# Will this change to a Trainium2 kernel pass its check?

The kernel runs 3 model parts in a row (switch, bloom560, glmedge) on the 8 cores of one Trainium2 chip. It is written with Tile and Bass and kept as a source tree under src/, which a build step joins into one file. The check builds it, runs it in the instruction-level simulator with the race detector on, and compares the outputs with a reference. The source before the change passes.

## The change

~~~diff
--- a/src/bloom560/outproj.py
+++ b/src/bloom560/outproj.py
@@ -22,7 +22,7 @@
     return ticks
 def norm(k, ticks):
     nc, a, pe, v, s, dve, act = k.nc, k.a, k.pe, k.nc.vector, k.nc.scalar, k.dve, k.act
-    warm(k, 3, 8)
+    warm(k, 3, 5)
     for i, (lo, hi) in enumerate(HALVES):
         pe.wait(v, ticks[i])
         last = v.bn_stats(out=a.st2[:, i, :], in_=a.ps[:, lo:hi])
--- a/src/bloom560/sections.py
+++ b/src/bloom560/sections.py
@@ -33,7 +33,7 @@
         glm_front.constants(k)
         touch(k, pe="wqkv2", act="qa2 vt2 v2 p2", dve="k2 qb2 s2 mix2")
         prepare.pad(k)
-        warm(k, 3, 5)
+        warm(k, 3, 9)
         rest(k, "z2t")
         load.load_up(k, (2, 7))
         load.load_row_biases(k)
--- a/src/common/softmax.py
+++ b/src/common/softmax.py
@@ -120,10 +120,10 @@
             if step >= 3:
                 self.mix(step - 3)
             at("mix")
+            if step % 4 == 2 and step >= 6:
+                self.normalize(step - 6, 4)
             if step % 4 == 3 and step >= 7:
-                self.normalize(step - 7, 4)
-            if step % 4 == 0 and step >= 8:
-                self.send(step - 8, 4)
+                self.send(step - 7, 4, on_act=step == n - 1)
         self.exp(n - 1)
         self.turn(n - 2)
         self.copy(n - 2)
@@ -132,7 +132,6 @@
         self.turn(n - 1, slice(1, 2))
         self.copy(n - 1)
         warm(self.k, 1, 1)
-        self.send(n - 8, 4, on_act=True)
         self.mix(n - 2)
         self.normalize(n - 4, 3)
         self.mix(n - 1)
--- a/src/common/stream.py
+++ b/src/common/stream.py
@@ -26,7 +26,7 @@
     for sem, count in tickets:
         engine.wait_ge(sem, count)
 def rest(k, name):
-    k.stream.load(getattr(k.a, name), k.a.first_column(name)[0:1, :], k.ins["bloom560_b_o"][0:1].unsqueeze(0))
+    k.stream.load(getattr(k.a, name), k.a.first_column(name)[64:65, :], k.ins["bloom560_b_o"][0:1].unsqueeze(0))
 def resume(k):
     k.act.wait(k.stream.queue, k.act.n)
     k.dve.wait(k.stream.queue, k.dve.n)
--- a/src/schedule.py
+++ b/src/schedule.py
@@ -10,7 +10,7 @@
     y2 = Blocks(k, [(a.y2_0, a.y2all_0, slice(0, 1024)), (a.y2_1, a.y2all_1, slice(1024, 2048))], k.outs[2])
     with k.tc.manual_schedule():
         switch.attend(k)
-        exchange(k, [(a.got1[:], a.mix1[:])], rearrange=HEADS)
+        exchange(k, [(a.got1a[0:64], a.mix1a[0:64]), (a.got1b[64:128], a.mix1b[64:128])], rearrange=HEADS)
         switch.dispatch(k)
         exchange(k, [(a.sent_in[:], a.sent[:])], rearrange=ROWS, sizes=dict(j=16))
         switch.expert(k)
--- a/src/switch/attention.py
+++ b/src/switch/attention.py
@@ -1,4 +1,4 @@
-import concourse.bass as bass
+from src.common.order import finished
 from src.common.softmax import Units, spread
 from src.switch import qkv
 class Attention(Units):
@@ -32,9 +32,12 @@
             self.k.act.wait(self.k.nc.tensor, self.v1[1])
         super().mix(u)
     def send(self, first, n, on_act=False):
-        for engine, tick in zip((self.k.nc.tensor, self.k.nc.vector, self.k.nc.scalar), (*self.late, self.late[1])):
-            self.k.pool.wait(engine, tick)
+        k = self.k
+        k.pool.wait(k.nc.tensor, self.late)
         super().send(first, n, on_act)
+        if first == 4:
+            finished(k, k.act, "mix1a")
+            finished(k, k.dve, "mix1a")
     def q(self, head, tile):
         return (self.k.a.qb1 if head else self.k.a.qa1)[:, 128 * tile : 128 * tile + 128]
     def bias(self, head, tile, n):
@@ -43,21 +46,10 @@
     def weights(self, p, j):
         return p[:, 512 * (j // 4) + j % 4 : 512 * (j // 4) + 512 : 4]
     def sent(self, g, i, n, turned, on_act):
-        k = self.k
-        if g < 2:
-            return spread(k.a.mix1[0:64, :, 64 * g : 64 * g + 64], i, n, turned)
-        half = k.half_s if on_act else k.half
-        return spread(Shifted(k.a.mix1[64:128, :, :], half * 64), i, n, turned)
+        a = self.k.a
+        return spread(a.mix1a[0:64, :, 64 * g : 64 * g + 64] if g < 2 else a.mix1b[64:128, :, :], i, n, turned)
     def run(self):
         super().run({
             (1, "score"): lambda: self.v(0), (2, "score"): lambda: self.v(1), (3, "score"): self.second_q, (6, "mix"): self.shared_q,
         })
-class Shifted:
-    def __init__(self, tile, at):
-        self.tile, self.at = tile, at
-    def __getitem__(self, key):
-        rows, receivers, columns = key
-        return self.tile[rows, receivers, bass.ds(self.at + columns.start, columns.stop - columns.start)]
-    def rearrange(self, pattern, **sizes):
-        return self.tile[:, :, bass.ds(self.at, 64)].rearrange(pattern, **sizes)
 
--- a/src/switch/outproj.py
+++ b/src/switch/outproj.py
@@ -7,12 +7,17 @@
 def begin(k):
     for lo, hi in WIDE:
         k.nc.tensor.matmul(k.a.ps[:, lo:hi], k.a.ident[:], k.a.xo[:, lo:hi], start=True, stop=False)
-def project(k):
+def project_own(k):
+    for lo, hi in WIDE:
+        for r in range(8):
+            k.nc.tensor.matmul(k.a.ps[:, lo:hi], k.a.got1a[:, r, :], k.a.wo1[:, r, lo:hi], start=False, stop=r == 7)
+def project_shared(k):
     nc, a = k.nc, k.a
     ticks = []
     for lo, hi in WIDE:
         for r in range(8):
-            last = nc.tensor.matmul(a.ps[:, lo:hi], a.got1[:, r, :], a.wo1[:, r, lo:hi], start=False, stop=r == 7)
+            rows = slice(64 * (r % 2), 64 * (r % 2) + 64)
+            last = nc.tensor.matmul(a.ps[rows, lo:hi], a.got1b[64:128, r, :], a.wo1[64:128, r, lo:hi], start=False, stop=r >= 6, skip_group_check=True)
         ticks.append(k.pe(last))
     return ticks
 def select(k, ticks):
@@ -28,7 +33,7 @@
     dve.wait(s, first)
     act.wait(s, act(s.activation(a.rr[:, 1:2], a.rr[:, 1:2], ACTF.Ln, bias=a.rr[:, 0:1])))
     rstd = act(s.activation(a.rr[:, 0:1], a.rr[:, 1:2], ACTF.Exp, scale=-0.5))
-    warm(k, 6, 6)
+    warm(k, 6, 4)
     act.wait(v, rstd)
     act.wait(s, rstd)
     wide = dve(v.tensor_scalar_mul(a.h1[:, 0:512], a.ps[:, 0:512], a.rr[:, 0:1]))
--- a/src/switch/plan.py
+++ b/src/switch/plan.py
@@ -12,7 +12,9 @@
     **stack(A0, ("s1", [2, 1024], F32), ("p1", [2, 1024], BF), ("nat1", [4, 64], BF)),
     **stack(WU2 + 24_576, ("pt1", [2, 1024], BF)),
     **stack(A0 + 45_088, ("qf1", [1024], BF), end=A0 + 48_160),
-    **stack(A0 + 24_576, ("qa1", [1024], BF), ("k1", [1024], BF), ("v1", [8, 2, 65], BF), ("qb1", [512], BF), ("mix1", [8, 128], BF), ("got1", [8, 128], BF)),
+    **stack(A0 + 24_576, ("qa1", [1024], BF), ("k1", [1024], BF), ("v1", [8, 2, 65], BF), ("qb1", [512], BF), ("mix1a", [8, 128], BF), ("got1a", [8, 128], BF)),
+    **stack(A0 + 22_016, ("mix1b", [8, 64], BF)),
+    **stack(A0 + 42_016, ("got1b", [8, 64], BF)),
     **stack(
         A0 + 35_872,
         ("sel", [2, 128], BF), ("comb", [2, 128], BF), ("compact", [2, 256], BF), ("expand", [2, 2, 128], BF),
--- a/src/switch/sections.py
+++ b/src/switch/sections.py
@@ -12,9 +12,9 @@
     with section(
         k, "switch_attention",
         pe="ps ident zeros six x1all h1t w_raw qa1 qb1 k1 p1 pt1 v1 nat1 flip",
-        act="ps x1all junk_s r1 colv h1t qf1 k1 v1 s1 negm1 p1 pt1 mix1",
-        dve="ps counti row16 colv x1all junk_v r1 h1t side k1 qf1 qa1 qb1 bias_a bias_b s1 negm1 pt1 rec1 nat1 mix1",
-        pool=constants.ALL + " w_raw six wext2 v1 mix1",
+        act="ps x1all junk_s r1 colv h1t qf1 k1 v1 s1 negm1 p1 pt1 mix1b",
+        dve="ps counti row16 colv x1all junk_v r1 h1t side k1 qf1 qa1 qb1 bias_a bias_b s1 negm1 pt1 rec1 nat1 mix1b",
+        pool=constants.ALL + " w_raw six wext2 v1 got1a",
     ):
         got_s = columns.load_sixes(k)
         nc.scalar.preload_act_table_set(LN_EXP)
@@ -27,7 +27,7 @@
         got_x |= front.load_x(k, 4, 4)
         got_w |= qkv.load_w(k, qkv.Q, qkv.V)
         k.pid, k.pid_sp = k.find(nc.vector, got_i), k.find(nc.sync, got_i)
-        k.half, k.half_s, k.half_sp = k.pid % 2, k.find(nc.scalar, got_i) % 2, k.pid_sp % 2
+        k.half, k.half_sp = k.pid % 2, k.pid_sp % 2
         got_w = qkv.own_first(k, got_w, k.find(nc.gpsimd, got_i) % 2)
         x = front.Tokens(k, got_x)
         for i in range(4):
@@ -68,7 +68,7 @@
         k.dve.wait(nc.gpsimd, k.dve.n)
         ones = k.pool(nc.gpsimd.memset(a.v1[:, :, :, 64:65], 1.0))
         late = constants.build(k)
-        zeros = k.pool(nc.gpsimd.memset(a.mix1[:], 0.0))
+        k.pool(nc.gpsimd.memset(a.got1a[:], 0.0))
         bloom_load.load_qkv(k, prepare.zero(k))
         bloom_load.load_up(k, (0,))
         keys = [qkv.keys(k, 0, first_k, on_act=True)]
@@ -82,24 +82,25 @@
         for ticket in got_b:
             nc.vector.wait_ge(*ticket)
         k.pool.wait(nc.tensor, got_w[qkv.V])
-        attention.Attention(k, x, ones, {0: [*keys, (k.dve, own)]}, (late, zeros)).run()
+        attention.Attention(k, x, ones, {0: [*keys, (k.dve, own)]}, late).run()
 def dispatch(k):
     a = k.a
     with section(
         k, "switch_dispatch",
-        pe="ps ident selg compact xo got1 wo1 sel h1 zeros below mown owner mine ones split blocks nrowb six eight sloperow",
+        pe="ps ident selg compact xo got1a got1b wo1 sel h1 zeros below mown owner mine ones split blocks nrowb six eight sloperow",
         act="ps zeros junk_s rr h1",
         dve="ps gown mown rank sel pos16 selg gall mall sums mine owner split nrow nrowb cnt row16 val compact count comb expand h1 rr colv ba2 bx2",
     ):
-        rest(k, "mix1")
+        rest(k, "mix1b")
         bloom_load.load_up(k, (1,))
         bloom_load.load_out_projection(k, (0,))
         route.masks(k)
         route.sender(k)
         outproj.begin(k)
         touch(k, pe="wo1", act="sent", dve="h1", bank=6, spare=5)
-        warm(k, 6, 6)
-        outproj.select(k, outproj.project(k))
+        outproj.project_own(k)
+        warm(k, 6, 2)
+        outproj.select(k, outproj.project_shared(k))
         finished(k, k.act, "sent")
         finished(k, k.dve, "sent")
         resume(k)
~~~

## Review

The diff splits mix1 and got1 into mix1a, mix1b, got1a and got1b, and moves the zeroing memset from mix1 to got1a. Which lines in src/ name mix1, got1, finished, rest or the send path, and which of them does the diff leave with an old name?

~~~text
$ grep -rnE 'mix1|got1|def finished|finished\(|def rest|self\.late|def exchange|first_column|k\.half|def touch' src
src/bloom560/sections.py:23:        finished(k, k.dve, "z2t")
src/bloom560/sections.py:60:        finished(k, k.dve, "own3")
src/bloom560/sections.py:62:        finished(k, k.pe, *(f"wu2_{i}" for i in range(8)))
src/bloom560/sections.py:68:        finished(k, k.act, "w3g")
src/bloom560/sections.py:70:        finished(k, k.act, "w3u")
src/bloom560/sections.py:75:        finished(k, k.dve, *"ps st2 mv2 shift2 z3 h3t junk3 r3 strip3 w3g z4".split())
src/switch/sections.py:15:        act="ps x1all junk_s r1 colv h1t qf1 k1 v1 s1 negm1 p1 pt1 mix1",
src/switch/sections.py:16:        dve="ps counti row16 colv x1all junk_v r1 h1t side k1 qf1 qa1 qb1 bias_a bias_b s1 negm1 pt1 rec1 nat1 mix1",
src/switch/sections.py:17:        pool=constants.ALL + " w_raw six wext2 v1 mix1",
src/switch/sections.py:30:        k.half, k.half_s, k.half_sp = k.pid % 2, k.find(nc.scalar, got_i) % 2, k.pid_sp % 2
src/switch/sections.py:71:        zeros = k.pool(nc.gpsimd.memset(a.mix1[:], 0.0))
src/switch/sections.py:90:        pe="ps ident selg compact xo got1 wo1 sel h1 zeros below mown owner mine ones split blocks nrowb six eight sloperow",
src/switch/sections.py:94:        rest(k, "mix1")
src/switch/sections.py:103:        finished(k, k.act, "sent")
src/switch/sections.py:104:        finished(k, k.dve, "sent")
src/switch/plan.py:15:    **stack(A0 + 24_576, ("qa1", [1024], BF), ("k1", [1024], BF), ("v1", [8, 2, 65], BF), ("qb1", [512], BF), ("mix1", [8, 128], BF), ("got1", [8, 128], BF)),
src/switch/outproj.py:15:            last = nc.tensor.matmul(a.ps[:, lo:hi], a.got1[:, r, :], a.wo1[:, r, lo:hi], start=False, stop=r == 7)
src/switch/attention.py:9:        self.late, self.v1 = late, {}
src/switch/attention.py:35:        for engine, tick in zip((self.k.nc.tensor, self.k.nc.vector, self.k.nc.scalar), (*self.late, self.late[1])):
src/switch/attention.py:48:            return spread(k.a.mix1[0:64, :, 64 * g : 64 * g + 64], i, n, turned)
src/switch/attention.py:49:        half = k.half_s if on_act else k.half
src/switch/attention.py:50:        return spread(Shifted(k.a.mix1[64:128, :, :], half * 64), i, n, turned)
src/switch/load.py:7:        st.load(a.bias_a, a.bias_a[:], src(pb, k.half_sp * (2 * 2047), (1, 128), (1, 1920))),
src/switch/load.py:8:        st.load(a.bias_b, a.bias_b[:], src(pb, 2047 + 512 - k.half_sp * 512, (1, 128), (1, 1408))),
src/switch/qkv.py:42:    return k.dve(k.nc.vector.tensor_scalar_mul(k.a.qb1[:], k.a.qf1[:, bass.ds(k.half * 512, 512)], k.a.side[:, 1:2]))
src/schedule.py:13:        exchange(k, [(a.got1[:], a.mix1[:])], rearrange=HEADS)
src/common/warm.py:6:def touch(k, pe="", act="", dve="", bank=7, spare=6):
src/common/warm.py:7:    nc, column = k.nc, k.a.first_column
src/common/arena.py:26:    def first_column(self, name):
src/common/stream.py:28:def rest(k, name):
src/common/stream.py:29:    k.stream.load(getattr(k.a, name), k.a.first_column(name)[0:1, :], k.ins["bloom560_b_o"][0:1].unsqueeze(0))
src/common/order.py:16:def finished(k, counter, *names):
src/common/exchange.py:5:def exchange(k, parts, then=None, moves=(), **pattern):
src/glmedge/sections.py:24:        finished(k, k.act, "y2_0")
src/glmedge/sections.py:25:        finished(k, k.dve, "y2_0")
src/glmedge/mlp.py:71:            finished(k, k.act, "part3_0")
src/glmedge/mlp.py:72:            finished(k, k.dve, "part3_0")
src/glmedge/front.py:18:    finished(k, dve, "y1b")
src/glmedge/front.py:27:    finished(k, dve, "y1b")
~~~

The grep listed the old names in src/switch/plan.py, sections.py, outproj.py, attention.py and in src/schedule.py; the diff renames each of them. Placement comes first, because mix1b and got1b get new offsets. Which tiles does src/switch/plan.py put at A0 + 22_016 and A0 + 42_016, and what surrounds them?

~~~text
$ cat -n src/switch/plan.py | sed -n '1,60p'
1	from src.common.arena import A0, BF, F32, I32, WD2, WU2, stack
2	from src.switch.config import SLOTS
3	E0 = WD2
4	N0 = WU2 + 37_376
5	PLAN = {
6	    **stack(E0, ("w_e_gate", [6, 1536], BF), ("w_e_up", [6, 1536], BF), ("w_e_down", [12, 768], BF), end=WU2),
7	    **stack(N0, ("w_raw", [3, 6, 192], BF), ("six", [1032], BF), ("eight", [1024], BF), end=N0 + 11_520),
8	    **stack(N0 + 11_520, ("wo1", [8, 768], BF), end=WU2 + 65_536),
9	    **stack(WU2 + 28_672, ("xo", [768], BF)),
10	    **stack(WU2 + 30_720, ("bias_a", [1920], BF), ("bias_b", [1408], BF), end=N0),
11	    **stack(A0, ("x1all", [8, 768], BF), ("h1t", [6, 1024], BF)),
12	    **stack(A0, ("s1", [2, 1024], F32), ("p1", [2, 1024], BF), ("nat1", [4, 64], BF)),
13	    **stack(WU2 + 24_576, ("pt1", [2, 1024], BF)),
14	    **stack(A0 + 45_088, ("qf1", [1024], BF), end=A0 + 48_160),
15	    **stack(A0 + 24_576, ("qa1", [1024], BF), ("k1", [1024], BF), ("v1", [8, 2, 65], BF), ("qb1", [512], BF), ("mix1", [8, 128], BF), ("got1", [8, 128], BF)),
16	    **stack(
17	        A0 + 35_872,
18	        ("sel", [2, 128], BF), ("comb", [2, 128], BF), ("compact", [2, 256], BF), ("expand", [2, 2, 128], BF),
19	        ("sent_in", [2, 768], BF), ("back_in", [2, 768], BF),
20	    ),
21	    **stack(WU2 + 21_504, ("junk_v", [768], BF), ("junk_s", [768], BF)),
22	    **stack(
23	        A0,
24	        ("h1", [768], BF), ("sent", [2, 768], BF), ("hc", [6, SLOTS], BF), ("hid1", [12, 192], BF), ("eo", [2, 768], BF),
25	        ("back", [2, 768], BF), ("relu1", [2, SLOTS], F32), end=A0 + 22_016,
26	    ),
27	    **stack(
28	        A0 + 48_160,
29	        ("r1", [8], F32), ("negm1", [12], F32), ("rec1", [4], F32), ("rr", [2], F32), end=A0 + 48_640,
30	    ),
31	}
32	FALLBACK = stack(
33	    A0 + 18_912,
34	    ("ft", [6, 128], BF), ("facc", [768], F32), ("fw", [2, 6, 128], BF), ("fd", [768], BF), ("frelu", [128], F32),
35	    ("fhid", [128], BF), ("fgate", [1], F32), ("fterm", [2, 768], BF), end=A0 + 35_872,
36	)
37	ROUTE = stack(
38	    WU2 + 61_184,
39	    ("count", [256], F32),
40	    ("pos16", [2, 16], F32),
41	    ("row16", [2], F32),
42	    ("counti", [256], I32),
43	    ("gown", [8], BF), ("gall", [8, 8], BF), ("mown", [8], BF), ("mall", [8, 8], BF), ("sums", [8], F32), ("mine", [8], BF), ("owner", [8, 16], BF), ("split", [8, 8], BF),
44	    ("rank", [8], F32), ("val", [2, 2], F32), ("nrow", [2], F32), ("nrowb", [2], BF), ("cnt", [64], F32), ("selg", [2, 128], BF), ("ncmax", [12], F32), ("flag", [2], I32), end=WU2 + 65_536,
45	)
~~~

The plan shows qa1, k1, v1, qb1, mix1 and got1 ending at A0 + 35_872. h1t spans A0 + 12_288 to A0 + 24_576, so mix1b at A0 + 22_016 lies inside it; got1b at A0 + 42_016 is where back_in begins after sel, comb, compact, expand and sent_in. Which lines of src/ use h1t, back_in, k.pool and constants.build?

~~~text
$ grep -rnE 'h1t\b|back_in|k\.pool|constants\.build|def build|A0 \+|stack\(A0|pool\.wait|nc\.gpsimd' src
src/bloom560/sections.py:14:        pe="ps comb back_in ident z2 zeros vrows vquads wraw2 ba2 wext2 bx2",
src/bloom560/plan.py:13:        ("vt2", [1024], BF), ("v2", [8, 2, 65], BF), ("nat2", [4, 64], BF), end=A0 + 22_016,
src/bloom560/plan.py:15:    **stack(A0 + 22_016, ("zall2_0", [8, 6, 64], BF), ("zall2_1", [8, 6, 64], BF), ("mix2", [8, 128], BF), ("got2", [8, 128], BF)),
src/bloom560/plan.py:16:    **stack(A0 + 22_016, ("hid2", [32, 128], BF), ("h3t", [8, 128], BF), ("z3", [1024], BF)),
src/bloom560/plan.py:17:    **stack(A0 + 38_944, ("y1b", [1024], BF), ("brow2", [2, 1024], BF), end=A0 + 45_088),
src/bloom560/plan.py:19:        A0 + 47_136,
src/bloom560/plan.py:20:        ("colv", [70], F32), ("ba2", [6], BF), ("bx2", [6], BF), ("negm2", [16], F32), ("rec2", [8], F32), ("bias2", [4], F32), ("st2", [4, 6], F32), ("mv2", [2], F32), ("shift2", [1], F32), end=A0 + 48_160,
src/bloom560/prepare.py:6:    a, g = k.a, k.nc.gpsimd
src/bloom560/prepare.py:7:    return k.pool(g.memset(a.wext2[:, :, 4:6, :], 0.0))
src/bloom560/prepare.py:15:    a, g, v, s, pool, dve, act = k.a, k.nc.gpsimd, k.nc.vector, k.nc.scalar, k.pool, k.dve, k.act
src/bloom560/prepare.py:17:    pool.wait(v, pool(g.iota(ints, pattern=[[1, 1024]], base=-896, channel_multiplier=-1)))
src/bloom560/load.py:3:    k.pool.wait(k.nc.sync, zeros)
src/switch/experts.py:46:    k.pool.wait(nc.tensor, zeros)
src/switch/sections.py:14:        pe="ps ident zeros six x1all h1t w_raw qa1 qb1 k1 p1 pt1 v1 nat1 flip",
src/switch/sections.py:15:        act="ps x1all junk_s r1 colv h1t qf1 k1 v1 s1 negm1 p1 pt1 mix1",
src/switch/sections.py:16:        dve="ps counti row16 colv x1all junk_v r1 h1t side k1 qf1 qa1 qb1 bias_a bias_b s1 negm1 pt1 rec1 nat1 mix1",
src/switch/sections.py:22:        k.pool.wait(nc.tensor, first)
src/switch/sections.py:31:        got_w = qkv.own_first(k, got_w, k.find(nc.gpsimd, got_i) % 2)
src/switch/sections.py:56:        k.pool.wait(nc.tensor, got_w[qkv.K])
src/switch/sections.py:58:        k.pool.wait(nc.tensor, got_w[qkv.Q])
src/switch/sections.py:68:        k.dve.wait(nc.gpsimd, k.dve.n)
src/switch/sections.py:69:        ones = k.pool(nc.gpsimd.memset(a.v1[:, :, :, 64:65], 1.0))
src/switch/sections.py:70:        late = constants.build(k)
src/switch/sections.py:71:        zeros = k.pool(nc.gpsimd.memset(a.mix1[:], 0.0))
src/switch/sections.py:79:        k.pool.wait(nc.vector, first)
src/switch/sections.py:84:        k.pool.wait(nc.tensor, got_w[qkv.V])
src/switch/sections.py:122:        tail = k.pool(nc.gpsimd.memset(a.hid1[:, :, experts.SLOTS :], 0.0))
src/switch/front.py:54:            out, in_, g = a.h1t[:, c, 512 * n : 512 * n + 512], a.bank(TURNED[b], dtype=BF)[:, 512 * (c % 2) :][:, 0:512], six(a, "switch_g_a", c)
src/switch/plan.py:11:    **stack(A0, ("x1all", [8, 768], BF), ("h1t", [6, 1024], BF)),
src/switch/plan.py:12:    **stack(A0, ("s1", [2, 1024], F32), ("p1", [2, 1024], BF), ("nat1", [4, 64], BF)),
src/switch/plan.py:14:    **stack(A0 + 45_088, ("qf1", [1024], BF), end=A0 + 48_160),
src/switch/plan.py:15:    **stack(A0 + 24_576, ("qa1", [1024], BF), ("k1", [1024], BF), ("v1", [8, 2, 65], BF), ("qb1", [512], BF), ("mix1", [8, 128], BF), ("got1", [8, 128], BF)),
src/switch/plan.py:17:        A0 + 35_872,
src/switch/plan.py:19:        ("sent_in", [2, 768], BF), ("back_in", [2, 768], BF),
src/switch/plan.py:25:        ("back", [2, 768], BF), ("relu1", [2, SLOTS], F32), end=A0 + 22_016,
src/switch/plan.py:28:        A0 + 48_160,
src/switch/plan.py:29:        ("r1", [8], F32), ("negm1", [12], F32), ("rec1", [4], F32), ("rr", [2], F32), end=A0 + 48_640,
src/switch/plan.py:33:    A0 + 18_912,
src/switch/plan.py:35:    ("fhid", [128], BF), ("fgate", [1], F32), ("fterm", [2, 768], BF), end=A0 + 35_872,
src/switch/attention.py:36:            self.k.pool.wait(engine, tick)
(72 lines in all)
~~~

The offsets place mix1b over h1t's blocks 4 and 5, and got1b inside back_in and, by the printed plan, inside brow2 of bloom560. The memset tick that earlier fed self.late is dropped by the diff. What do src/switch/sections.py lines 10 to 89 order around the memset and the attention run?

~~~text
$ cat -n src/switch/sections.py | sed -n '10,89p'
10	def attend(k):
11	    nc, a = k.nc, k.a
12	    with section(
13	        k, "switch_attention",
14	        pe="ps ident zeros six x1all h1t w_raw qa1 qb1 k1 p1 pt1 v1 nat1 flip",
15	        act="ps x1all junk_s r1 colv h1t qf1 k1 v1 s1 negm1 p1 pt1 mix1",
16	        dve="ps counti row16 colv x1all junk_v r1 h1t side k1 qf1 qa1 qb1 bias_a bias_b s1 negm1 pt1 rec1 nat1 mix1",
17	        pool=constants.ALL + " w_raw six wext2 v1 mix1",
18	    ):
19	        got_s = columns.load_sixes(k)
20	        nc.scalar.preload_act_table_set(LN_EXP)
21	        first = constants.begin(k)
22	        k.pool.wait(nc.tensor, first)
23	        warm(k, 3, 12)
24	        got_i = k.load_index()
25	        got_x = front.load_x(k, 0, 2) | front.load_x(k, 2, 2)
26	        got_w = qkv.load_w(k, qkv.K)
27	        got_x |= front.load_x(k, 4, 4)
28	        got_w |= qkv.load_w(k, qkv.Q, qkv.V)
29	        k.pid, k.pid_sp = k.find(nc.vector, got_i), k.find(nc.sync, got_i)
30	        k.half, k.half_s, k.half_sp = k.pid % 2, k.find(nc.scalar, got_i) % 2, k.pid_sp % 2
31	        got_w = qkv.own_first(k, got_w, k.find(nc.gpsimd, got_i) % 2)
32	        x = front.Tokens(k, got_x)
33	        for i in range(4):
34	            x.square(i)
35	            if i % 2:
36	                x.rstd(i // 2)
37	        nc.tensor.wait_ge(*got_s)
38	        sixes = columns.turn_sixes(k, a.bank(1))
39	        for i in range(4):
40	            x.scale(i)
41	            if i % 2:
42	                x.turn(i // 2)
43	        gain = columns.copy_sixes(k, a.bank(1), sixes)
44	        warm(k, 3, 5)
45	        got_b = load.load_bias(k)
46	        load.load_out_projection(k)
47	        load.load_own_tokens(k)
48	        route.load_gates(k)
49	        load.load_expert(k, "gate")
50	        columns.load_rest(k)
51	        load.load_expert(k, "up")
52	        for engine in (nc.scalar, nc.vector):
53	            k.dve.wait(engine, gain)
54	        for b in (1, 0, 2):
55	            x.out(0, b)
56	        k.pool.wait(nc.tensor, got_w[qkv.K])
57	        first_k = qkv.project(k, qkv.K, 0, x)
58	        k.pool.wait(nc.tensor, got_w[qkv.Q])
59	        first_q = qkv.project(k, qkv.Q, 0, x)
60	        for i in range(4, 8):
61	            x.square(i)
62	        x.rstd(2)
63	        x.rstd(3)
64	        for i in range(4, 8):
65	            x.scale(i)
66	            if i % 2:
67	                x.turn(i // 2)
68	        k.dve.wait(nc.gpsimd, k.dve.n)
69	        ones = k.pool(nc.gpsimd.memset(a.v1[:, :, :, 64:65], 1.0))
70	        late = constants.build(k)
71	        zeros = k.pool(nc.gpsimd.memset(a.mix1[:], 0.0))
72	        bloom_load.load_qkv(k, prepare.zero(k))
73	        bloom_load.load_up(k, (0,))
74	        keys = [qkv.keys(k, 0, first_k, on_act=True)]
75	        queries = qkv.queries(k, 0, first_q, on_act=True)
76	        for b in range(3):
77	            x.out(1, b)
78	        second_k = qkv.project(k, qkv.K, 1, x)
79	        k.pool.wait(nc.vector, first)
80	        own = qkv.own(k, 0, queries)
81	        keys.append(qkv.keys(k, 1, second_k, on_act=True))
82	        for ticket in got_b:
83	            nc.vector.wait_ge(*ticket)
84	        k.pool.wait(nc.tensor, got_w[qkv.V])
85	        attention.Attention(k, x, ones, {0: [*keys, (k.dve, own)]}, (late, zeros)).run()
86	def dispatch(k):
87	    a = k.a
88	    with section(
89	        k, "switch_dispatch",
~~~

The diff also reorders the software pipeline, since it moves normalize and send to earlier steps. In which order do src/common/softmax.py lines 66 to 145 run score, turn, mix, normalize and send, and which counters do their waits use?

~~~text
$ cat -n src/common/softmax.py | sed -n '66,145p'
66	        on_dve = u in self.on_dve or u == self.last
67	        eng, c, copy = (nc.vector, k.dve, nc.vector.tensor_copy) if on_dve else (nc.scalar, k.act, nc.scalar.copy)
68	        for i, lo, hi, bank in self.halves(u):
69	            self.wait(eng, "turn", u, i)
70	            if u >= 2 and not i:
71	                self.wait(eng, "mix", u - 2)
72	            self.t["copy", u, i] = c, c(copy(self.pt[:, u % 2, 128 * lo : 128 * hi], k.a.bank(bank, dtype=BF)[:, 0 : 128 * (hi - lo)]))
73	    def mix(self, u):
74	        k, nc, (bank, place), taken = self.k, self.k.nc, self.mixed(u), COLUMNS[self.units[u][0]]
75	        if u % 4 == 0 and u >= 8:
76	            self.wait(nc.tensor, "sent", u - 8)
77	        if u == self.last:
78	            self.wait(nc.tensor, "sent", u - 7)
79	        out, v, n = k.a.bank(bank)[:, 128 * place : 128 * place + 65], self.values[:].rearrange("p j h e -> p j (h e)"), self.units[u][2] // 128
80	        for i, lo, hi, _ in self.halves(u):
81	            self.wait(nc.tensor, "copy", u, i)
82	            for j in range(lo, hi):
83	                last = nc.tensor.matmul(out, self.pt[:, u % 2, 128 * j : 128 * j + 128], v[:, j, taken], start=j == 0, stop=j == n - 1)
84	        self.t["mix", u] = k.pe, k.pe(last)
85	    def places(self, first, n):
86	        lo = min(self.mixed(u)[1] for u in range(first, first + n))
87	        return slice(lo, lo + n)
88	    def normalize(self, first, n):
89	        k, v, at = self.k, self.k.nc.vector, self.places(first, n)
90	        out = k.a.bank(self.mixed(first)[0]).rearrange("p (u e) -> p u e", u=4)[:, at, :]
91	        self.wait(v, "mix", first + n - 1)
92	        k.dve.wait(v, k.dve(v.reciprocal(self.rec[:, at], out[:, :, 64])))
93	        self.t["nat", first] = k.dve, k.dve(v.tensor_tensor(self.nat[:, at, :], out[:, :, 0:64], self.rec[:, at].unsqueeze(2).broadcast_to([128, n, 64]), op=ALU.mult))
94	    def send(self, first, n, on_act=False):
95	        k, nc, at, head = self.k, self.k.nc, self.places(first, n), self.units[first][0]
96	        self.wait(nc.tensor, "nat", first)
97	        turned = k.a.bank(self.mixed(first)[0], dtype=BF)[0:64, 0:512]
98	        for u in range(at.start, at.stop):
99	            last = nc.tensor.transpose(turned[:, 128 * u : 128 * u + 128], self.nat[:, u, :], self.back[:])
100	        eng, c = (nc.scalar, k.act) if on_act else (nc.vector, k.dve)
101	        k.pe.wait(eng, k.pe(last))
102	        for out, in_ in self.sent(first // 4, at.start, n, turned[:, 128 * at.start : 128 * at.stop], on_act):
103	            last = self.deliver(eng, head, out, in_, on_act)
104	        self.t["sent", first] = c, c(last)
105	    def deliver(self, eng, head, out, in_, on_act):
106	        return eng.copy(out, in_) if on_act else eng.tensor_copy(out, in_)
107	    def run(self, beside):
108	        n = self.last + 1
109	        for step in range(n):
110	            at = lambda place: beside[step, place]() if (step, place) in beside else None
111	            self.score(step)
112	            self.maximum(step)
113	            if step >= 1:
114	                self.exp(step - 1)
115	            at("score")
116	            if step >= 2:
117	                self.turn(step - 2)
118	                self.copy(step - 2)
119	            at("turn")
120	            if step >= 3:
121	                self.mix(step - 3)
122	            at("mix")
123	            if step % 4 == 3 and step >= 7:
124	                self.normalize(step - 7, 4)
125	            if step % 4 == 0 and step >= 8:
126	                self.send(step - 8, 4)
127	        self.exp(n - 1)
128	        self.turn(n - 2)
129	        self.copy(n - 2)
130	        self.turn(n - 1, slice(0, 1))
131	        self.mix(n - 3)
132	        self.turn(n - 1, slice(1, 2))
133	        self.copy(n - 1)
134	        warm(self.k, 1, 1)
135	        self.send(n - 8, 4, on_act=True)
136	        self.mix(n - 2)
137	        self.normalize(n - 4, 3)
138	        self.mix(n - 1)
139	        self.send(n - 4, 3, on_act=True)
140	        self.normalize(n - 1, 1)
141	        self.send(n - 1, 1)
142	        warm(self.k, 1, 5)
~~~

Sections.py shows late from constants.build and the memset tick after it; the diff of softmax.py moves send(0) into step 7 and send(4) into step 11, with mix(8) ahead of send(4); as send(0) comes at step 7, the sent(0) wait at step 11 finds nothing missing. Which lines of src/common/constants.py wait on Pool's or DVE's ticks before build?

~~~text
$ grep -rnE . src/common/constants.py
1:from src.common.arena import BF, C0, F32, I32, stack
2:from src.common.columns import NT
3:from src.common.kernel import ALU
4:PLAN = stack(
5:    C0,
6:    ("vrows", [128], BF), ("vquads", [512], BF),
7:    ("cols", [NT], F32),
8:    ("index", [1], I32), ("sloperow", [2], BF),
9:    ("ident", [128], BF),
10:    ("flip", [128], BF),
11:    ("below", [128], BF),
12:    ("blocks", [128], BF),
13:    ("ones", [128], BF),
14:    ("zeros", [512], BF),
15:    ("same16", [16], BF),
16:    ("side", [2], F32),
17:)
18:ALL = "side ident flip below blocks ones zeros count pos16 counti row16 same16 owner"
19:def ramp(k, tile, fill, compare, pattern, base=0, step=1):
20:    return k.nc.gpsimd.affine_select(out=tile, in_=tile, pattern=pattern, compare_op=compare, fill=fill, base=base, channel_multiplier=step)
21:def begin(k):
22:    a, g, pool = k.a, k.nc.gpsimd, k.pool
23:    numbers(k, pool(g.iota(a.counti[:, 252:253], pattern=[[0, 1]], base=0, channel_multiplier=1)))
24:    g.memset(a.zeros[:], 0.0)
25:    g.memset(a.six[:, 1024:], 0.0)
26:    g.memset(a.ones[:], 1.0)
27:    g.memset(a.side[:], 1.0)
28:    pool.wait(g, pool(g.memset(a.ident[:], 0.0)))
29:    ramp(k, a.ident[:], 1.0, ALU.not_equal, [[-1, 128]])
30:    for i in range(2):
31:        base, step = (-64, 1) if i else (63, -1)
32:        last = ramp(k, a.side[:, i : i + 1], 0.0, ALU.is_ge, [[0, 1]], base=base, step=step)
33:    return pool(last)
34:def numbers(k, counted):
35:    a, v, dve = k.a, k.nc.vector, k.dve
36:    k.pool.wait(v, counted)
37:    v.tensor_scalar(a.counti[:, 253:254], a.counti[:, 252:253], 15, None, op0=ALU.bitwise_and)
38:    dve.wait(v, dve(v.tensor_scalar(a.counti[:, 254:255], a.counti[:, 252:253], 2, 7, op0=ALU.logical_shift_right, op1=ALU.bitwise_and)))
39:    dve(v.tensor_copy(a.row16[:, 0:2], a.counti[:, 253:255]))
40:def build(k):
(55 lines in all)
~~~

The grep printed 40 of 55 lines and stopped at def build on line 40, so late's return was not shown. Lines 34 to 39 have DVE writing counti and row16 during begin. What does build in src/common/constants.py lines 40 to 55 issue, and which tick does it return as late for the wait that send keeps on nc.tensor?

~~~text
$ cat -n src/common/constants.py | sed -n '40,55p'
40	def build(k):
41	    a, g, pool = k.a, k.nc.gpsimd, k.pool
42	    g.memset(a.flip[:], 0.0)
43	    g.memset(a.below[:], 0.0)
44	    pool.wait(g, pool(g.memset(a.blocks[:], 0.0)))
45	    ramp(k, a.flip[:], 1.0, ALU.not_equal, [[1, 128]], base=-127)
46	    ramp(k, a.below[:], 1.0, ALU.is_ge, [[-1, 128]])
47	    ramp(k, a.blocks[:], 0.0625, ALU.is_ge, [[-16, 8], [0, 16]])
48	    g.iota(a.counti[:, 0:192], pattern=[[1, 192]], base=0, channel_multiplier=0)
49	    pool.wait(g, pool(g.iota(a.counti[:, 192:256], pattern=[[1, 64]], base=128, channel_multiplier=0)))
50	    pool.wait(g, pool(g.tensor_copy(a.count[:], a.counti[:])))
51	    pool.wait(g, pool(g.iota(a.counti[:, 0:32], pattern=[[16, 2], [1, 16]], base=0, channel_multiplier=0)))
52	    pool.wait(g, pool(g.tensor_copy(a.pos16[:].rearrange("p a j -> p (a j)"), a.counti[:, 0:32])))
53	    g.tensor_scalar(a.same16[:], a.count[:, 0:16], a.row16[:, 0:1], None, op0=ALU.is_equal)
54	    pool.wait(g, pool(g.tensor_scalar(a.owner[:], a.count[:, 0:8].unsqueeze(2).broadcast_to([128, 8, 16]), a.row16[:, 1:2], None, op0=ALU.is_equal)))
55	    return pool(g.tensor_scalar(a.row16[:, 1:2], a.row16[:, 0:1], 16.0, None, op0=ALU.add))
~~~

Line 55 returns as late the Pool tick of the row16 write, and send keeps only a tensor wait on it; the got1a memset comes after it, and no printed wait names that memset's own tick. The diff imports finished from src.common.order. How do src/common/order.py's finished and any section code there turn the pool=got1a and mix1a names into waits?

~~~text
$ cat -n src/common/order.py | sed -n '1,70p'
1	from contextlib import contextmanager
2	class Counter:
3	    def __init__(self, tc, name, engine):
4	        self.sem, self.engine, self.n = tc.alloc_semaphore(name), engine, 0
5	        self.seen = {}
6	    def __call__(self, ins, by=1):
7	        ins.then_inc(self.sem, by)
8	        self.n += by
9	        return self.n
10	    def wait(self, engine, tick):
11	        if tick > self.seen.get(engine, 0):
12	            engine.wait_ge(self.sem, tick)
13	            self.seen[engine] = tick
14	    def reset(self):
15	        self.n, self.seen = 0, {}
16	def finished(k, counter, *names):
17	    k.early.setdefault((counter.sem, counter.n), []).extend(getattr(k.a, x)[:] for x in names)
18	@contextmanager
19	def section(k, name, **uses):
20	    counters = dict(pe=k.pe, act=k.act, dve=k.dve, pool=k.pool)
21	    for c in counters.values():
22	        c.reset()
23	    k.stream.reset()
24	    k.early, done = {}, {}
25	    with k.tc.tile_critical(name=name, done=done):
26	        yield
27	        for which, names in uses.items():
28	            c = counters[which]
29	            assert c.n, (name, which)
30	            done.setdefault((c.sem, c.n), []).extend(getattr(k.a, x)[:] for x in names.split())
31	        for key, tensors in (*k.early.items(), *k.stream.done.items()):
32	            done.setdefault(key, []).extend(tensors)
~~~

The got1a memset's ordering with the incoming DMA turns on the exchange that the diff calls with two parts. Which counts does src/common/exchange.py wait for, and how does it treat each part?

~~~text
$ cat -n src/common/exchange.py | sed -n '1,70p'
1	from concourse import mybir
2	from concourse.replica_groups import get_cc_xor_peer_info
3	from src.common.arena import BF
4	from src.common.kernel import CORES
5	def exchange(k, parts, then=None, moves=(), **pattern):
6	    n, sent = len(parts), k.nc.gpsimd.remote_dma_broadcast_local_sem_inc * len(parts)
7	    outs = [out for out, _ in parts] + [every for _, every, _ in moves]
8	    with k.tc.collective(replica_groups=CORES, shared_outs=outs, sems=n + 1 + len(moves)) as cc:
9	        for (out, in_), sem in zip(parts, cc.sems):
10	            inc = cc.remote_dma_broadcast_einops(out, in_, remote_sem=sem, local_sem=cc.sems[n], **pattern)
11	            cc.wait_inc(sem, inc, acquire=[out])
12	        cc.wait_inc(cc.sems[n], sent, acquire_for_writing=[in_ for _, in_ in parts], block_collective=True)
13	        if then:
14	            then()
15	            send_to_rank0(k, cc, moves, cc.sems[n + 1 :])
16	def on_rank0(k, work):
17	    for arm in k.tc.SwitchCoreId([mybir.EngineType.SP], n=128):
18	        if arm.logical % 8 == 0:
19	            work()
20	def to_rank0(k, moves):
21	    with k.tc.collective(replica_groups=CORES, shared_outs=[every for _, every, _ in moves], sems=len(moves), stream=moves[0][0].tensor.name) as cc:
22	        send_to_rank0(k, cc, moves, cc.sems, barrier=True)
23	def send_to_rank0(k, cc, moves, sems, barrier=False):
24	    for arm in k.tc.SwitchCoreId([mybir.EngineType.Pool], n=128):
25	        rank = arm.logical % 8
26	        if rank:
27	            peer = get_cc_xor_peer_info(arm.logical, rank, node_id_4=arm.node_id_4)
28	            route = dict(pid=peer.peer_pid, routing_id=peer.peer_routing_id, dma_engine_mask=peer.peer_dma_mask)
29	            for (part, _, place), sem in zip(moves, sems):
30	                cc.remote_dma(place(rank), part, remote_sem=sem, **route)
31	            continue
32	        if barrier:
33	            cc.wait_entry_barrier(synchronizes=[])
34	        masks = [get_cc_xor_peer_info(arm.logical ^ r, r, node_id_4=arm.node_id_4).peer_dma_mask for r in range(1, 8)]
35	        for (_, every, _), sem in zip(moves, sems):
36	            cc.wait_inc(sem, sum(mask.bit_count() for mask in masks), acquire=[every])
37	class Rows:
38	    def __init__(self, k, tile, out):
39	        self.k, self.tile = k, tile
40	        self.every = k.nc.dram_tensor(f"{tile.name}_all", [8, 128, tile.shape[1]], BF)
41	        self.rows = out[:, :].rearrange("(b r j) f -> b r j f", b=4, r=8)
42	    def own(self):
43	        self.k.nc.sync.dma_start(out=self.rows[:, 0, :, :], in_=self.tile[:])
44	    def send(self):
45	        to_rank0(self.k, [(self.tile[:], self.every[:, :, :], lambda rank: self.every[rank, :, :])])
46	    def store(self):
47	        pieces = lambda rows: rows.rearrange("r j f -> r (j f)").rearrange("r (c e) -> c r e", e=2048)
48	        for b in range(4):
49	            self.k.nc.sync.dma_start(out=pieces(self.rows[b, 1:, :, :]), in_=pieces(self.every[1:, 32 * b : 32 * b + 32, :]))
50	class Blocks:
51	    def __init__(self, k, tiles, out):
52	        self.k, self.tiles, self.out = k, tiles, out
53	    def own(self):
54	        for tile, _, cols in self.tiles:
55	            self.k.nc.scalar.dma_start(out=self.out[0:16, cols], in_=tile[0:16, :])
56	    def moves(self):
57	        place = lambda every: lambda rank: every[16 * rank : 16 * rank + 16, :]
58	        return [(tile[0:16, :], every[:, :], place(every)) for tile, every, _ in self.tiles]
59	    def store(self):
60	        for _, every, cols in self.tiles:
61	            self.k.nc.sync.dma_start(out=self.out[16:, cols], in_=every[16:, :])
~~~

Order.py releases each tile passed to finished at the counter value held when finished is called, and each tile in the section's lists at the counter value held when the body ends; exchange.py names each received part in a wait on a semaphore of its own, and the sources of all parts in one shared wait. The first normalize now runs at step 6, right after shared_q, and the first send at step 7; second_q stays at step 3, before both. In src/switch/attention.py, how many units exist, and at which steps do second_q and shared_q run?

~~~text
$ cat -n src/switch/attention.py | sed -n '1,64p'
1	import concourse.bass as bass
2	from src.common.softmax import Units, spread
3	from src.switch import qkv
4	class Attention(Units):
5	    units = [(0, i, 1024) for i in range(8)] + [(1, i, 1024) for i in range(4)]
6	    on_dve = (1, 3, 5, 7, 9)
7	    def __init__(self, k, tokens, ones, ready, late):
8	        super().__init__(k)
9	        self.late, self.v1 = late, {}
10	        a = k.a
11	        self.key, self.values = a.k1, a.v1
12	        self.s, self.p, self.pt, self.nat, self.negm, self.rec, self.back = a.s1, a.p1, a.pt1, a.nat1, a.negm1, a.rec1, a.flip
13	        self.tokens, self.ones, self.ready = tokens, ones, ready
14	    def v(self, n):
15	        self.v1[n] = qkv.values(self.k, n, qkv.project_v(self.k, n, self.tokens, range(4)), self.ones)
16	    def second_q(self):
17	        k = self.k
18	        tick = qkv.queries(k, 1, qkv.project(k, qkv.Q, 1, self.tokens), on_act=False)
19	        self.ready[4] = [(k.dve, qkv.own(k, 1, tick))]
20	    def shared_q(self):
21	        self.ready[8] = [(self.k.dve, qkv.shared(self.k))]
22	    def score(self, u):
23	        for counter, tick in self.ready.get(u, ()):
24	            counter.wait(self.k.nc.tensor, tick)
25	        super().score(u)
26	    def turn(self, u, *only):
27	        if u < 2:
28	            self.k.act.wait(self.k.nc.tensor, self.v1[u])
29	        super().turn(u, *only)
30	    def mix(self, u):
31	        if u == 0:
32	            self.k.act.wait(self.k.nc.tensor, self.v1[1])
33	        super().mix(u)
34	    def send(self, first, n, on_act=False):
35	        for engine, tick in zip((self.k.nc.tensor, self.k.nc.vector, self.k.nc.scalar), (*self.late, self.late[1])):
36	            self.k.pool.wait(engine, tick)
37	        super().send(first, n, on_act)
38	    def q(self, head, tile):
39	        return (self.k.a.qb1 if head else self.k.a.qa1)[:, 128 * tile : 128 * tile + 128]
40	    def bias(self, head, tile, n):
41	        table, at = (self.k.a.bias_b, 128 * (3 - tile)) if head else (self.k.a.bias_a, 128 * (7 - tile))
42	        return table[:, at : at + n]
43	    def weights(self, p, j):
44	        return p[:, 512 * (j // 4) + j % 4 : 512 * (j // 4) + 512 : 4]
45	    def sent(self, g, i, n, turned, on_act):
46	        k = self.k
47	        if g < 2:
48	            return spread(k.a.mix1[0:64, :, 64 * g : 64 * g + 64], i, n, turned)
49	        half = k.half_s if on_act else k.half
50	        return spread(Shifted(k.a.mix1[64:128, :, :], half * 64), i, n, turned)
51	    def run(self):
52	        super().run({
53	            (1, "score"): lambda: self.v(0), (2, "score"): lambda: self.v(1), (3, "score"): self.second_q, (6, "mix"): self.shared_q,
54	        })
55	class Shifted:
56	    def __init__(self, tile, at):
57	        self.tile, self.at = tile, at
58	    def __getitem__(self, key):
59	        rows, receivers, columns = key
60	        return self.tile[rows, receivers, bass.ds(self.at + columns.start, columns.stop - columns.start)]
61	    def rearrange(self, pattern, **sizes):
62	        return self.tile[:, :, bass.ds(self.at, 64)].rearrange(pattern, **sizes)
~~~

Attention.py line 5 gives 12 units, so step 11 is the last, on_act holds there and first == 4 falls at step 11; second_q ends at step 3. The shared Units loop also moves for bloom560. Which src/ lines subclass Units, place work beside a step, override send or deliver, use skip_group_check, or define HEADS?

~~~text
$ grep -rnE '\(Units\)|units = |on_dve = |def (send|sent|deliver|score|mixed|first_column|spread)\b|"(mix|score|turn)"\)|skip_group_check|HEADS|def (shared|own)\(|exchange\(k|self\.(late|back)|z2t|row16' src
src/bloom560/sections.py:15:        act="ps zeros y0b mv2 z2t",
src/bloom560/sections.py:18:        touch(k, pe="comb", act="z2t", dve="y0b z2")
src/bloom560/sections.py:23:        finished(k, k.dve, "z2t")
src/bloom560/sections.py:37:        rest(k, "z2t")
src/bloom560/mlp.py:35:            last = nc.tensor.matmul(a.ps[:, lo:hi], a.hid2[:, m, :], w[:, m % 4, lo:hi], start=False, stop=m == FT - 1, skip_group_check=True)
src/bloom560/front.py:28:        out = a.z2t[:, :, 3 * i : 3 * i + 3, :].rearrange("p c k j -> p k c j")
src/bloom560/plan.py:12:        ("y0b", [768], BF), ("z2", [768], BF), ("z2t", [2, 6, 64], BF), ("qa2", [1024], BF), ("qb2", [1024], BF), ("k2", [1024], BF),
src/bloom560/outproj.py:8:    return k.nc.tensor.matmul(k.a.ps[:, lo : lo + 512], k.a.ones[0:1, :], k.a.brow2[0:1, i, lo : lo + 512], start=start, stop=False, skip_group_check=True)
src/bloom560/outproj.py:14:        nc.tensor.matmul(a.ps[:, lo:hi], a.ident[:], a.y0b[:, at : at + hi - lo], start=False, stop=False, skip_group_check=True)
src/bloom560/outproj.py:20:            last = nc.tensor.matmul(a.ps[:, lo:hi], a.got2[:, r, :], a.wo2[:, r, lo:hi], start=False, stop=r == 7, skip_group_check=True)
src/bloom560/attention.py:3:class Attention(Units):
src/bloom560/attention.py:5:    units = [(h, i, 128 * i + 128) for h, tiles in order for i in tiles]
src/bloom560/attention.py:6:    on_dve = (1, 3, 5, 7, 9, 13)
src/bloom560/attention.py:11:        self.s, self.p, self.pt, self.nat, self.negm, self.rec, self.back = a.s2, a.p2, a.pt2, a.nat2, a.negm2, a.rec2, a.ident
src/bloom560/attention.py:16:    def score(self, u):
src/bloom560/attention.py:36:    def sent(self, g, i, n, turned, on_act):
src/bloom560/attention.py:47:        (1, "score"): lambda: (one.project(V, second), one.take(V)),
src/bloom560/attention.py:48:        (2, "score"): lambda: two.project(K, first), (2, "turn"): one.turn,
src/bloom560/attention.py:49:        (3, "score"): lambda: (two.project(K, second), two.take(K)),
src/bloom560/attention.py:50:        (3, "mix"): lambda: two.project(Q, first, one.ticks[Q]),
src/bloom560/attention.py:51:        (4, "turn"): lambda: two.project(Q, second), (5, "score"): lambda: two.take(Q),
src/bloom560/attention.py:52:        (5, "turn"): lambda: two.project(V, first, two.ticks[K]),
src/bloom560/attention.py:53:        (6, "turn"): lambda: two.project(V, second), (7, "score"): lambda: two.take(V),
src/bloom560/attention.py:54:        (8, "score"): two.turn,
src/switch/fallback.py:36:            nc.tensor.matmul(a.ps[:, lo:hi], a.ident[:], a.fterm[:, i, lo:hi], start=False, stop=i == 1, skip_group_check=True)
src/switch/sections.py:16:        dve="ps counti row16 colv x1all junk_v r1 h1t side k1 qf1 qa1 qb1 bias_a bias_b s1 negm1 pt1 rec1 nat1 mix1",
src/switch/sections.py:92:        dve="ps gown mown rank sel pos16 selg gall mall sums mine owner split nrow nrowb cnt row16 val compact count comb expand h1 rr colv ba2 bx2",
src/switch/route.py:48:    v.tensor_scalar(a.val[:, 0, :], a.row16[:], a.nrow[:, 0:1], None, op0=ALU.is_lt)
src/switch/route.py:49:    dve.wait(v, dve(v.tensor_scalar(a.val[:, 1, :], a.row16[:], a.nrow[:, 1:2], 1.0, op0=ALU.add, op1=ALU.add)))
src/switch/plan.py:41:    ("row16", [2], F32),
src/switch/attention.py:4:class Attention(Units):
src/switch/attention.py:5:    units = [(0, i, 1024) for i in range(8)] + [(1, i, 1024) for i in range(4)]
src/switch/attention.py:6:    on_dve = (1, 3, 5, 7, 9)
src/switch/attention.py:9:        self.late, self.v1 = late, {}
src/switch/attention.py:12:        self.s, self.p, self.pt, self.nat, self.negm, self.rec, self.back = a.s1, a.p1, a.pt1, a.nat1, a.negm1, a.rec1, a.flip
src/switch/attention.py:22:    def score(self, u):
src/switch/attention.py:34:    def send(self, first, n, on_act=False):
src/switch/attention.py:35:        for engine, tick in zip((self.k.nc.tensor, self.k.nc.vector, self.k.nc.scalar), (*self.late, self.late[1])):
src/switch/attention.py:45:    def sent(self, g, i, n, turned, on_act):
src/switch/attention.py:53:            (1, "score"): lambda: self.v(0), (2, "score"): lambda: self.v(1), (3, "score"): self.second_q, (6, "mix"): self.shared_q,
(72 lines in all)
~~~

skip_group_check is already passed in bloom560 and fallback matmuls; HEADS was not among the printed lines. Project_shared contracts rows 64 to 127 into output rows 0 to 63 or 64 to 127, and the exchange sends 64-row parts. Which lines in lib/concourse restrict matmul tile positions, or part rows in remote_dma_broadcast_einops?

~~~text
$ grep -rnE 'def remote_dma_broadcast_einops|remote_dma_broadcast_local_sem_inc|tile_position.*(==|not in|assert| in |%|=)|assert.*(base_partition|num_partitions|start_partition|partition_size)|skip_group_check:|if not skip_group_check' lib/concourse
(library or docs, not printed)
~~~

The grep listed skip_group_check and tile_position in the stubs, but no printed line limits the tile positions. It also pointed to lib/concourse/bass.py line 945, a start-partition assertion whose function was not shown, so refusal of a part at row 64 stays open. Open too are HEADS and the library's handling of partial acquires. Does the changed kernel pass, as the ordering lines that were read suggest?

## Verdict

1. The change splits mix1 and got1 by rows, sends and normalizes earlier, and zeroes got1a instead of mix1.
2. Memory: mix1b (A0 + 22_016, 8*64*2 = 1_024 bytes) lies in h1t. Projections on h1t stand at steps 1 to 3 (attention.py 53); group 2 is sent after the loop, and its copies wait for later PE transposes (softmax.py 101). got1b fills the first 1_024 bytes of back_in; dispatch lists got1b under pe.
3. Earlier sends: normalize(4) waits for mix(7), which follows send(0)'s transposes on PE; mix(8) waits for sent(0), mix(11) for sent(4). Each wait names a tick already emitted, so no cycle shows.
4. Late: constants.py 55 follows flip's write at 45; the tensor wait stays. The vector and scalar waits guarded mix1's memset, which is gone. row16 remains in the pool and dve lists.
5. The got1a memset is covered by the pool list (order.py 27-30), and its rows 0 to 63 by shared_outs (exchange.py 8); likely the barrier honours it.
6. mix1a is released after send(4) on both counters. rest moves to row 64, inside mix1b[64:128], which exchange.py 12 acquires for writing.
7. project_shared uses rows 64*(r % 2), matching pid % 2.
8. The heaviest risk, open, is refusal of a part starting at row 64 (bass.py 945 was not opened). HEADS and tile positions are also open. Passing is likely.

Forecast: passes.

## The check

~~~text
tile_stack_switch_bloom560_glmedge.py: 40 modules, 1779 lines
Relative error of output 0 in the simulator: 4.141e-03
Relative error of output 1 in the simulator: 6.881e-03
Relative error of output 2 in the simulator: 8.033e-03
1 passed
~~~

## What the pass rests on

The kernel passed, so the open part at row 64, HEADS and the tile positions did not cause a refusal or wrong values. The got1a memset is the new guard: the exchange fills rows 0 to 63 while project_own takes the whole tile. Which lines of src/ now write or read got1a, and does any of them fill rows 64 to 127 besides the memset?

~~~text
$ grep -rnE 'got1a|got1b|mix1a|self\.late|late =' src
src/bloom560/sections.py:52:        late = load.load_down(k, range(5, 8))
src/switch/sections.py:17:        pool=constants.ALL + " w_raw six wext2 v1 got1a",
src/switch/sections.py:70:        late = constants.build(k)
src/switch/sections.py:71:        k.pool(nc.gpsimd.memset(a.got1a[:], 0.0))
src/switch/sections.py:90:        pe="ps ident selg compact xo got1a got1b wo1 sel h1 zeros below mown owner mine ones split blocks nrowb six eight sloperow",
src/switch/plan.py:15:    **stack(A0 + 24_576, ("qa1", [1024], BF), ("k1", [1024], BF), ("v1", [8, 2, 65], BF), ("qb1", [512], BF), ("mix1a", [8, 128], BF), ("got1a", [8, 128], BF)),
src/switch/plan.py:17:    **stack(A0 + 42_016, ("got1b", [8, 64], BF)),
src/switch/outproj.py:13:            k.nc.tensor.matmul(k.a.ps[:, lo:hi], k.a.got1a[:, r, :], k.a.wo1[:, r, lo:hi], start=False, stop=r == 7)
src/switch/outproj.py:20:            last = nc.tensor.matmul(a.ps[rows, lo:hi], a.got1b[64:128, r, :], a.wo1[64:128, r, lo:hi], start=False, stop=r >= 6, skip_group_check=True)
src/switch/attention.py:9:        self.late, self.v1 = late, {}
src/switch/attention.py:36:        k.pool.wait(k.nc.tensor, self.late)
src/switch/attention.py:39:            finished(k, k.act, "mix1a")
src/switch/attention.py:40:            finished(k, k.dve, "mix1a")
src/switch/attention.py:50:        return spread(a.mix1a[0:64, :, 64 * g : 64 * g + 64] if g < 2 else a.mix1b[64:128, :, :], i, n, turned)
src/schedule.py:13:        exchange(k, [(a.got1a[0:64], a.mix1a[0:64]), (a.got1b[64:128], a.mix1b[64:128])], rearrange=HEADS)
~~~

The grep answered that got1a is filled by the memset on line 71 of src/switch/sections.py and by the exchange on line 13 of src/schedule.py for rows 0 to 63; no printed line but line 71 fills rows 64 to 127. Line 13 of outproj.py reads the tile without a row limit. Does the kernel fail when the memset covers rows 0 to 63 alone?

The memset of got1a on line 71 of src/switch/sections.py gives rows 64 to 127 their zeros, because the exchange delivers rows 0 to 63. project_own multiplies the tile without a row limit by wo1, so those rows must be zero for the shared head to be counted by project_shared alone. With the memset cut to rows 0 to 63, the PE should read rows 64 to 127 of got1a that were never written through that tile, and the read check should stop the run in the matmul on line 13 of src/switch/outproj.py.

~~~diff
--- a/src/switch/sections.py
+++ b/src/switch/sections.py
@@ -68,7 +68,7 @@
         k.dve.wait(nc.gpsimd, k.dve.n)
         ones = k.pool(nc.gpsimd.memset(a.v1[:, :, :, 64:65], 1.0))
         late = constants.build(k)
-        k.pool(nc.gpsimd.memset(a.got1a[:], 0.0))
+        k.pool(nc.gpsimd.memset(a.got1a[0:64], 0.0))
         bloom_load.load_qkv(k, prepare.zero(k))
         bloom_load.load_up(k, (0,))
         keys = [qkv.keys(k, 0, first_k, on_act=True)]
~~~

Likely a bad read: the simulator should report an uninitialized or conflicting read of got1a, rows 64 to 127, at the project_own matmul on line 13 of src/switch/outproj.py, before any output is compared.

~~~text
tile_stack_switch_bloom560_glmedge.py: 40 modules, 1779 lines
E   concourse.bass_interp.WorkerFailure: Worker process crashed during simulation: 1 (exit code 1), 2 (exit code 1), 3 (exit code 1), 4 (exit code 1), 5 (exit code 1), 6 (exit code 1), 7 (exit code 1), 8 (exit code 1)
E   Worker 1 raised RuntimeError: Attempt to read data for sbuf tensor timed_kernel/got1a_129 (id: 42) accessed memory that's partially uninitialized [len(self.mem_ids) = 162]
E   caused by RuntimeError: in instruction I-1153: OpDebugInfo(OpDebugInfoData { op_name: None, tensorizer_id: None, filename: Some("tile_stack_switch_bloom560_glmedge.py"), lineno: Some(315), bass_funcname: Some("switch_outproj__project_own"), kernel_name: Some("test_tile_stack_switch_bloom560_glmedge:timed_kernel"), 
E   (The other workers' errors are in this exception's `raised`, and on stderr.)
1 failed
~~~

## Why

The exchange on line 13 of src/schedule.py delivers rows 0 to 63 of got1a, while project_own in src/switch/outproj.py multiplies all its rows by wo1. The memset on line 71 of src/switch/sections.py fills the remaining rows, 64 to 127, with zeros, so they add nothing to the product. With that memset cut to rows 0 to 63, worker 1 reported a partially uninitialized read of got1a in project_own. That run bears out that the pass rests on those rows being written; it does not isolate their zero value, the memset's order, the early release of mix1a or the earlier sends. In these versions, switch's output projection passed where the exchange, alone or with a memset, had filled every row read from the received tiles, and failed where half the rows of one were left unwritten.

Read before the verdict: src/switch/plan.py:1-60, src/switch/sections.py:10-89, src/common/softmax.py:66-145, src/common/constants.py:40-55, src/common/order.py:1-70, src/common/exchange.py:1-70, src/switch/attention.py:1-64.
